# Will this change to a Trainium2 kernel pass its check?

The kernel runs 3 model parts in a row (ditl, mixerb, mamba370) on the 8 cores of one Trainium2 chip. It is written with Tile and Bass and kept as a source tree under src/, which a build step joins into one file. The check builds it, runs it in the instruction-level simulator with the race detector on, and compares the outputs with a reference. The source before the change passes.

## The change

~~~diff
--- a/src/common/owner.py
+++ b/src/common/owner.py
@@ -1,8 +1,8 @@
 from typing import NamedTuple
 from src.common.arena import Buf
 from src.common.pe import accumulate
+from src.common.roles import OWN
 from src.common.types import ALU, BF16, CORES, F32, P
-OWN = P // CORES
 GQ = CORES
 Q = 4
 class Rows(NamedTuple):
--- a/src/common/roles.py
+++ b/src/common/roles.py
@@ -1,16 +1,29 @@
 import numpy as np
 from concourse import bass
-from src.common.types import CORES, F32, P
+from src.common.arena import Buf
+from src.common.types import ALU, BF16, CORES, F32, P
 GROUPS, QUARTERS = 2, 4
+OWN = P // CORES
 ALL = ("core_a", "core_b", "hbm")
 GROUP = "core_a"
 QUARTER = ("core_b", "hbm")
-def load_mask(k):
-    rows = np.zeros((CORES, P, GROUPS), np.float32)
+def bufs(first, last):
+    return [
+        Buf("roles", (GROUPS + OWN,), F32, first, last),
+        Buf("group_ident", (GROUPS, P), BF16, first, last),
+        Buf("own_pick", (GROUPS, GROUPS * OWN), BF16, first, last),
+    ]
+def load(k):
+    table = np.zeros((CORES, P, GROUPS + OWN), np.float32)
     for core in range(CORES):
-        rows[core, :, core // QUARTERS] = 1.0
-    table = k.nc.inline_tensor(rows, name="group_masks")
-    out = k.sb["group_mask"]
-    k.nc.sync.dma_start(out=out[:], in_=table[bass.ds(k.mine, 1), :, :].rearrange("o p g -> (o p) g"))
-    return out
+        table[core, :, core // QUARTERS] = 1.0
+        table[core, core * OWN + np.arange(OWN), GROUPS + np.arange(OWN)] = 1.0
+    rows = k.nc.inline_tensor(table, name="core_roles")
+    return [("roles", rows[bass.ds(k.mine, 1), :, :].rearrange("o p c -> (o p) c"))]
+def matrices(k):
+    nc, sb, roles = k.nc, k.sb, k.sb["roles"]
+    nc.gpsimd.memset(sb["own_pick"][:], 0.0)
+    for g in range(GROUPS):
+        nc.gpsimd.tensor_scalar(sb["group_ident"][:, g, :], k.const.ident[:], roles[:, g : g + 1], None, ALU.mult)
+        nc.gpsimd.tensor_copy(sb["own_pick"][:, g, g * OWN : (g + 1) * OWN], roles[:, GROUPS:])
 
--- a/src/ditl/modulation.py
+++ b/src/ditl/modulation.py
@@ -1,5 +1,7 @@
 from src.common.owner import OWN, Q
 from src.common.pe import fold_bias
+from src.common.project import OWNED, WIDTH
+from src.common.roles import GROUPS
 from src.common.types import ACT, ALU, CORES, P
 from src.ditl.config import HALVES, MODS, TILES
 def activate(k, cols):
@@ -52,8 +54,14 @@
     nc, sb = k.nc, k.sb
     for n in ("att", "ff"):
         nc.gpsimd.tensor_tensor(sb[f"ditl_gated_{n}"][:], sb[f"ditl_bias_{n}"][:], sb[f"ditl_gate_{n}"][:], ALU.mult)
-    for half in HALVES:
-        nc.gpsimd.tensor_tensor(sb[f"ditl_x1_{half}"][:], sb[f"ditl_x_own_{half}"][:], sb["ditl_gated_att"][:], ALU.add)
+    for half, first in HALVES.items():
+        bank = k.ps.take((WIDTH,))
+        for g in range(GROUPS):
+            x = sb[f"ditl_x{first // P + g}"]
+            for q in range(Q):
+                out = bank[q * OWNED : (q + 1) * OWNED, :]
+                nc.tensor.matmul(out, lhsT=sb["own_pick"][:, g, :], rhs=x[:, q * WIDTH : (q + 1) * WIDTH], start=g == 0, stop=g == 1)
+        nc.vector.tensor_tensor(sb[f"ditl_x1_{half}"][:], bank[:], sb["ditl_gated_att"][:], ALU.add)
 def shift(k, cols):
     fold_bias(k, k.sb["ditl_up_bias"], k.sb["ditl_w_up"], k.sb["ditl_up_shift"], cols["b_up"])
 
--- a/src/ditl/plan.py
+++ b/src/ditl/plan.py
@@ -11,7 +11,7 @@
 OWNED = 2 * owner.OWN
 def bufs(start):
     one = [
-        *(Buf(f"ditl_x{i}", (D,), BF16, start, "ditl_norm") for i in range(4)),
+        *(Buf(f"ditl_x{i}", (D,), BF16, start, "ditl_attn") for i in range(4)),
         Buf("ditl_xhat", (4, D), BF16, "ditl_norm", "ditl_norm"),
         Buf("ditl_w_mod0", (TILES, MODS[0]), BF16, start, "ditl_norm"),
         Buf("ditl_w_mod1", (TILES, MODS[1]), BF16, start, "ditl_attn"),
@@ -44,7 +44,6 @@
             Buf(f"ditl_mix_{half}", (2, P), BF16, "ditl_attn", "ditl_proj"),
             Buf(f"ditl_mixT_{half}", (CORES, OWNED), BF16, "ditl_attn", "ditl_ffn"),
             Buf(f"ditl_mix_in_{half}", (CORES, OWNED), BF16, start, "ditl_ffn"),
-            Buf(f"ditl_x_own_{half}", (256,), BF16, start, "ditl_proj"),
             Buf(f"ditl_x1_{half}", (256,), F32, "ditl_attn", LAST),
             Buf(f"ditl_xhat1_{half}", (256,), BF16, "ditl_proj", LAST),
             Buf(f"ditl_h1T_{half}", (TILES, OWNED), BF16, "ditl_proj", LAST),
@@ -72,8 +71,6 @@
     bias = k.ins["ditl_b_mod"][my_mods(k, step)].rearrange("(o n) -> o n", o=1)
     loads = [(f"ditl_b_mod{step}", [(k.sb[f"ditl_b_mod{step}"][:1, :], bias)])]
     return loads + [(f"ditl_w_mod{step}", tiled(k.ins["ditl_w_mod"][:, my_mods(k, step)]))]
-def own_rows(k, tile):
-    return k.ins["ditl_x"][bass.ds(k.mine * owner.OWN + tile * P, owner.OWN), :]
 def early_loads(k):
     return [(f"ditl_x{i}", k.ins["ditl_x"][i * P : (i + 1) * P, :]) for i in range(4)]
 def qkv_loads(k):
@@ -85,13 +82,6 @@
     wide = lambda view, n: view.to_broadcast([view.shape[0], n, 256])
     loads.append(("ditl_bias_att", [(att[:], wide(chunks["ditl_b_o"], quarter))]))
     loads.append(("ditl_bias_ff", [(ff[g * 64 : (g + 1) * 64, :], wide(chunks["ditl_b_down"], owner.OWN)) for g in range(2)]))
-    for half, first in HALVES.items():
-        tile, parts = k.sb[f"ditl_x_own_{half}"], []
-        for q in range(owner.Q):
-            for g in range(2):
-                at = q * quarter + g * owner.OWN
-                parts.append((tile[at : at + owner.OWN, :], own_rows(k, first // P + g)[:, q * 256 : (q + 1) * 256]))
-        loads.append((f"ditl_x_own_{half}", parts))
     return loads
 def late_loads(k, *names):
     return [(f"ditl_{n}", tiled(k.ins[f"ditl_{n}"])) for n in names]
--- a/src/mamba370/plan.py
+++ b/src/mamba370/plan.py
@@ -17,6 +17,8 @@
         Buf("mamba_rows", (HEADS,), BF16, always, "mamba_in"),
         Buf("mamba_per_head", (3, HEADS), F32, start, "mamba_ssd"),
         Buf("mamba_skip", (2, P), BF16, start, "mamba_ssd"),
+        Buf("mamba_tap_rows", (2 * CHANNELS,), BF16, always, "mamba_in"),
+        Buf("mamba_tap_cols", (4, TAPS), F32, start, "mamba_in"),
         Buf("mamba_taps", (4 * TAPS, P), BF16, start, "mamba_ssd"),
         Buf("mamba_xhat", (2, UNIQUE * P), BF16, "mamba_norm", "mamba_norm"),
         Buf("mamba_hT", (UNIQUE, 256), BF16, "mamba_norm", "mamba_ssd"),
@@ -41,12 +43,11 @@
     ]
 INBOXES = ["mamba_y_in", "mamba_all"]
 def vectors(k):
-    mine, taps = bass.ds(k.mine * CHANNELS, CHANNELS), k.ins["mamba370_taps"]
-    out = {}
-    for j in range(TAPS):
-        out[f"tap{j}v"] = taps[j : j + 1, mine].rearrange("o (n p) -> (o n) p", p=P)
-        out[f"tap{j}pg"] = taps[j : j + 1, INNER:].rearrange("o (n p) -> (o n) p", p=P)
-    return out | {"g_a": rows_of(k.ins["mamba370_g_a"]), "g_o": rows_of(k.ins["mamba370_g_o"])}
+    return {n: rows_of(k.ins[f"mamba370_{n}"]) for n in ("g_a", "g_o")}
+def tap_loads(k):
+    rows, taps = k.sb["mamba_tap_rows"], k.ins["mamba370_taps"]
+    own = bass.ds(k.mine * CHANNELS, CHANNELS)
+    return [("mamba_tap_rows", [(rows[:TAPS, :CHANNELS], taps[:, own]), (rows[:TAPS, CHANNELS:], taps[:, INNER:])])]
 def loads(k):
     w, u = k.sb["mamba_w"], k.ins["mamba370_w_u"]
     own = bass.ds(k.mine * CHANNELS, CHANNELS)
--- a/src/mamba370/weights.py
+++ b/src/mamba370/weights.py
@@ -1,5 +1,5 @@
-from src.common.pe import diagonal, pick
-from src.common.types import ACT, ALU, P
+from src.common.pe import diagonal, pick, transpose
+from src.common.types import ACT, ALU, BF16, P
 from src.mamba370.config import HEAD, HEADS, TAPS, TILES, UNIQUE
 from src.mamba370.plan import ROW_VECTORS
 def fold_gain(k, cols, tiles):
@@ -11,12 +11,14 @@
             nc.vector.scalar_tensor_tensor(eff[:, c, :], w[:, r, :], g[:, r : r + 1], eff[:, c, :], ALU.mult, ALU.add)
 def half_gain(k, cols):
     k.nc.gpsimd.tensor_scalar(k.sb["mamba_half_gain"][:], cols["g_o"], 0.5, None, ALU.mult)
-def taps(k, cols):
-    d = k.sb["mamba_taps"]
-    for j in range(TAPS):
-        for i in range(4):
-            col = cols[f"tap{j}v"][:, i : i + 1] if i < 2 else cols[f"tap{j}pg"][:, i - 2 : i - 1]
-            diagonal(k, d[:, 4 * i + j, :], col, 0.5)
+def taps(k):
+    rows, cols, bank = k.sb["mamba_tap_rows"], k.sb["mamba_tap_cols"], k.ps.take((4, TAPS), BF16)
+    for i in range(4):
+        transpose(k, bank[:, i, :], rows[:TAPS, i * P : (i + 1) * P])
+    k.nc.vector.tensor_copy(cols[:], bank[:])
+    for i in range(4):
+        for j in range(TAPS):
+            diagonal(k, k.sb["mamba_taps"][:, 4 * i + j, :], cols[:, i, j : j + 1], 0.5)
 def heads(k):
     nc, out, bank = k.nc, k.sb["mamba_per_head"], k.ps.take((3, HEADS))
     nc.scalar.preload_act_table_set("natural_log_exp_and_others")
--- a/src/schedule.py
+++ b/src/schedule.py
@@ -1,15 +1,12 @@
 from contextlib import ExitStack
 from concourse import mybir
-from src.common import consts, layout
-from src.common.arena import Buf
+from src.common import consts, layout, roles
 from src.common.columns import Columns
 from src.common.columns import bufs as column_bufs
 from src.common.exchange import Link
 from src.common.kernel import Kernel
 from src.common.pe import warm
-from src.common.roles import load_mask
 from src.common.stream import Stream
-from src.common.types import BF16, F32, P
 from src.ditl import ffn, modulation, norm_in, proj, qkv
 from src.ditl import plan as ditl
 from src.ditl.attention import Attention
@@ -25,9 +22,8 @@
 BY_HAND = {mybir.EngineType.PE, mybir.EngineType.Activation, mybir.EngineType.DVE, mybir.EngineType.Pool}
 def plan():
     first, last = STAGES[0], STAGES[-1]
-    roles = [Buf("group_mask", (2,), F32, first, last), Buf("group_ident", (2, P), BF16, first, last)]
-    late = column_bufs("late", 60, "ditl_norm", "ditl_ffn", last)
-    shared = [*consts.bufs(first, last), *layout.bufs(first, last), *roles, *late]
+    late = column_bufs("late", 44, "ditl_mod", "ditl_ffn", last)
+    shared = [*consts.bufs(first, last), *layout.bufs(first, last), *roles.bufs(first, last), *late]
     return [*shared, *ditl.bufs(first), *mixer.bufs(first, ("ditl_attn", "ditl_proj")), *mamba.bufs(first, "ditl_ffn")]
 def run(tc, ins, outs):
     with ExitStack() as stack:
@@ -42,20 +38,22 @@
         first_layer(k, cols)
         second_layer(k)
         third_layer(k)
-def small_loads(k):
+def small_loads(k, part):
+    if part == 0:
+        k.late = Columns(k, "late", mixer.vectors(k.ins) | mamba.vectors(k))
+        k.stream.feed(k.late.loads, k.nc.scalar)
+        return
     for name in ("mixerb_bias_rows", "mamba_rows"):
         k.nc.gpsimd.memset(k.sb[name][:], 0.0)
-    k.stream.feed(ditl.small_loads(k))
-    k.mask = load_mask(k)
-    k.late = Columns(k, "late", mixer.vectors(k.ins) | mamba.vectors(k))
-    k.stream.feed(mixer.row_loads(k, "mixerb_bias_rows", [k.ins[n] for n in mixer.BIASES]))
-    k.stream.feed(mixer.row_loads(k, "mamba_rows", [k.ins[f"mamba370_{n}"] for n in mamba.ROW_VECTORS]))
-    k.stream.feed(k.late.loads)
+    k.stream.feed(ditl.small_loads(k), k.nc.scalar)
+    k.stream.feed(mixer.row_loads(k, "mixerb_bias_rows", [k.ins[n] for n in mixer.BIASES]), k.nc.scalar)
+    k.stream.feed(mixer.row_loads(k, "mamba_rows", [k.ins[f"mamba370_{n}"] for n in mamba.ROW_VECTORS]), k.nc.scalar)
 def first_layer(k, cols):
     at = k.sb.enter
     at("ditl_mod")
     cols.turn()
     modulation.activate(k, cols)
+    small_loads(k, 0)
     at("ditl_norm")
     banks = norm_in.banks(k)
     warm(k, 4)
@@ -67,14 +65,16 @@
         norm_in.rows(k, t)
         norm_in.turn(k, t, banks)
         warm(k, 3)
+    small_loads(k, 1)
     qkv.prepare(k)
     k.lay = layout.Layout(k)
     modulation.selectors(k)
+    roles.matrices(k)
     warm(k, 6)
     modulation.first_norm(k)
     k.stream.feed(ditl.mod_loads(k, 1))
+    k.stream.feed(roles.load(k) + mamba.tap_loads(k))
     k.stream.feed(ditl.late_loads(k, "w_o", "w_up", "w_down"))
-    small_loads(k)
     norm_in.modulate(k, banks)
     at("ditl_qkv")
     qkv.keys(k, cols)
@@ -127,8 +127,6 @@
         mlps["crit"].down(2 * g + 1, "v")
         mlps["crit"].send(g)
     k.late.turn()
-    for g in range(2):
-        k.nc.vector.tensor_scalar(k.sb["group_ident"][:, g, :], k.const.ident[:], k.mask[:, g : g + 1], None, consts.ALU.mult)
     ends["rest"].product()
     ends["rest"].sum()
     token.column_sums(k, 0)
@@ -146,7 +144,7 @@
     ffn.Mlp(k, "crit").store(HALVES["crit"])
     at("mixerb_channel0")
     channel.norm(k, 0, banks, late, lambda: warm(k, 8))
-    channel.mlp_part(k, 0, lambda: weights.taps(k, late))
+    channel.mlp_part(k, 0, lambda: weights.taps(k))
     rest.up(0)
     k.end.residual()
     token.column_sums(k, 1)
~~~

## Review

The diff moves several loads to other queues, replaces ditl_x_own tiles by a selection matmul and places roles.matrices before roles.load in first_layer. First question: in which order does src/schedule.py issue loads and stages?

~~~text
$ cat -n src/schedule.py | sed -n '1,80p'
1	from contextlib import ExitStack
2	from concourse import mybir
3	from src.common import consts, layout
4	from src.common.arena import Buf
5	from src.common.columns import Columns
6	from src.common.columns import bufs as column_bufs
7	from src.common.exchange import Link
8	from src.common.kernel import Kernel
9	from src.common.pe import warm
10	from src.common.roles import load_mask
11	from src.common.stream import Stream
12	from src.common.types import BF16, F32, P
13	from src.ditl import ffn, modulation, norm_in, proj, qkv
14	from src.ditl import plan as ditl
15	from src.ditl.attention import Attention
16	from src.ditl.config import FFN, HALVES
17	from src.mamba370 import in_proj, out_proj, ssd, weights
18	from src.mamba370 import norm_in as mamba_norm
19	from src.mamba370 import plan as mamba
20	from src.mixerb import channel, token
21	from src.mixerb import plan as mixer
22	from src.mixerb import rows as mixer_rows
23	STAGES = ["start", *ditl.STAGES, *mixer.STAGES, *mamba.STAGES, "end"]
24	SENDS = 26
25	BY_HAND = {mybir.EngineType.PE, mybir.EngineType.Activation, mybir.EngineType.DVE, mybir.EngineType.Pool}
26	def plan():
27	    first, last = STAGES[0], STAGES[-1]
28	    roles = [Buf("group_mask", (2,), F32, first, last), Buf("group_ident", (2, P), BF16, first, last)]
29	    late = column_bufs("late", 60, "ditl_norm", "ditl_ffn", last)
30	    shared = [*consts.bufs(first, last), *layout.bufs(first, last), *roles, *late]
31	    return [*shared, *ditl.bufs(first), *mixer.bufs(first, ("ditl_attn", "ditl_proj")), *mamba.bufs(first, "ditl_ffn")]
32	def run(tc, ins, outs):
33	    with ExitStack() as stack:
34	        k = Kernel(tc, ins, outs, stack, plan(), STAGES)
35	        k.link = Link(k, stack, [*ditl.INBOXES, *mixer.INBOXES, *mamba.INBOXES], SENDS)
36	        stack.enter_context(tc.manual_schedule(engines=BY_HAND))
37	        k.const, k.stream = consts.Consts(k), Stream(k)
38	        cols = Columns(k, "ditl", ditl.vectors(k))
39	        k.stream.feed(cols.loads, k.nc.scalar)
40	        k.stream.feed(ditl.mod_loads(k, 0))
41	        k.stream.feed(ditl.early_loads(k))
42	        first_layer(k, cols)
43	        second_layer(k)
44	        third_layer(k)
45	def small_loads(k):
46	    for name in ("mixerb_bias_rows", "mamba_rows"):
47	        k.nc.gpsimd.memset(k.sb[name][:], 0.0)
48	    k.stream.feed(ditl.small_loads(k))
49	    k.mask = load_mask(k)
50	    k.late = Columns(k, "late", mixer.vectors(k.ins) | mamba.vectors(k))
51	    k.stream.feed(mixer.row_loads(k, "mixerb_bias_rows", [k.ins[n] for n in mixer.BIASES]))
52	    k.stream.feed(mixer.row_loads(k, "mamba_rows", [k.ins[f"mamba370_{n}"] for n in mamba.ROW_VECTORS]))
53	    k.stream.feed(k.late.loads)
54	def first_layer(k, cols):
55	    at = k.sb.enter
56	    at("ditl_mod")
57	    cols.turn()
58	    modulation.activate(k, cols)
59	    at("ditl_norm")
60	    banks = norm_in.banks(k)
61	    warm(k, 4)
62	    mod = modulation.product(k, 0)
63	    modulation.send(k, 0, mod)
64	    k.stream.feed(ditl.qkv_loads(k), behind=k.link.last_send)
65	    warm(k, 6)
66	    for t in range(4):
67	        norm_in.rows(k, t)
68	        norm_in.turn(k, t, banks)
69	        warm(k, 3)
70	    qkv.prepare(k)
71	    k.lay = layout.Layout(k)
72	    modulation.selectors(k)
73	    warm(k, 6)
74	    modulation.first_norm(k)
75	    k.stream.feed(ditl.mod_loads(k, 1))
76	    k.stream.feed(ditl.late_loads(k, "w_o", "w_up", "w_down"))
77	    small_loads(k)
78	    norm_in.modulate(k, banks)
79	    at("ditl_qkv")
80	    qkv.keys(k, cols)
~~~

The printed lines show roles.matrices would stand before first_norm at line 74 and roles.load after mod_loads at line 75. Hazards so far: reading roles before its load, lifetimes in the arena, and PSUM banks. Next: what does k.stream.feed do with a load and its queue?

~~~text
$ cat -n src/common/stream.py | sed -n '1,60p'
1	from src.common.order import hold
2	from src.common.types import P
3	RING = 28
4	LOADED = 16
5	def tiled(tensor):
6	    return tensor.rearrange("(n p) m -> p n m", p=P)
7	class Stream:
8	    def __init__(self, k):
9	        self.k, self.at = k, 0
10	        self.ring = [k.tc.alloc_semaphore(f"stream{i}") for i in range(RING)]
11	    def _turn(self):
12	        self.at += 1
13	        return self.ring[(self.at - 1) % RING]
14	    def feed(self, loads, queue=None, behind=None):
15	        queue = queue or self.k.nc.sync
16	        for name, src in loads:
17	            tile, done, sem = self.k.sb[name], {}, self._turn()
18	            parts = src if isinstance(src, list) else [(tile[:], src)]
19	            with self.k.tc.tile_critical(name=f"load_{name}", done=done) as section:
20	                for out, view in parts:
21	                    queue.dma_start(out=out, in_=view).then_inc(sem, LOADED)
22	                done[sem, LOADED * len(parts)] = [tile[:]]
23	            if behind is not None:
24	                hold(self.k, section, behind, "the send before is through")
~~~

The order of roles.matrices and roles.load is known from src/schedule.py and the diff. This look asks how src/common/arena.py places tiles, when a tile is opened, and what k.sb.enter and k.sb[name] do.

~~~text
$ cat -n src/common/arena.py | sed -n '1,80p'
1	from typing import NamedTuple
2	from src.common.types import P, SIZE
3	ROOM = 196 * 1024
4	class Buf(NamedTuple):
5	    name: str
6	    shape: tuple
7	    dtype: object
8	    first: str
9	    last: str
10	    @property
11	    def bytes(self):
12	        n = SIZE[self.dtype]
13	        for d in self.shape:
14	            n *= d
15	        return -(-n // 64) * 64
16	def pack(bufs, stages):
17	    when = {s: i for i, s in enumerate(stages)}
18	    span = {b.name: (when[b.first], when[b.last]) for b in bufs}
19	    placed, at = [], {}
20	    for b in sorted(bufs, key=lambda b: (span[b.name][0] - span[b.name][1], span[b.name][0], -b.bytes)):
21	        lo, hi = span[b.name]
22	        assert lo <= hi, b
23	        busy = sorted((at[o.name], at[o.name] + o.bytes) for o in placed if span[o.name][0] <= hi and lo <= span[o.name][1])
24	        spot = 0
25	        for start, end in busy:
26	            if spot + b.bytes <= start:
27	                break
28	            spot = max(spot, end)
29	        at[b.name] = spot
30	        placed.append(b)
31	    top = max(at[b.name] + b.bytes for b in bufs)
32	    assert top <= ROOM, f"the plan needs {top} bytes of a partition"
33	    return at
34	class Arena:
35	    def __init__(self, pool, bufs, stages):
36	        self.pool = pool
37	        self.bufs = {b.name: b for b in bufs}
38	        assert len(self.bufs) == len(bufs), "two buffers share a name"
39	        self.at = pack(bufs, stages)
40	        self.tiles = {}
41	        self.when = {s: i for i, s in enumerate(stages)}
42	        self.now = 0
43	    def enter(self, stage):
44	        assert self.when[stage] >= self.now, f"{stage} comes too late"
45	        self.now = self.when[stage]
46	    def __getitem__(self, name):
47	        b = self.bufs[name]
48	        assert self.when[b.first] <= self.now <= self.when[b.last], f"{name} is not planned for stage {self.now}"
49	        if name not in self.tiles:
50	            self.tiles[name] = self.pool.tile([P, *b.shape], b.dtype, name=name, tag=name, offset=self.at[name])
51	        return self.tiles[name]
~~~

This look asks where group_ident and the stages after ditl_norm are used in the later part of src/schedule.py.

~~~text
$ cat -n src/schedule.py | sed -n '78,157p'
78	    norm_in.modulate(k, banks)
79	    at("ditl_qkv")
80	    qkv.keys(k, cols)
81	    qkv.queries(k, cols, "crit", "v")
82	    at("ditl_attn")
83	    crit, rest = Attention(k, "crit"), Attention(k, "rest")
84	    crit.scores(0)
85	    crit.scores(1)
86	    qkv.values(k)
87	    crit.maxima(0)
88	    crit.maxima(1)
89	    qkv.queries(k, cols, "rest", "a")
90	    crit.weights(0)
91	    crit.weights(1)
92	    mod = modulation.product(k, 1)
93	    crit.values(0)
94	    modulation.send(k, 1, mod)
95	    crit.values(1)
96	    crit.turn("v", cols["b_v"])
97	    proj.send(k, "crit")
98	    k.stream.feed(mixer.loads(k, 0)[:-1], behind=k.link.last_send)
99	    rest.scores(0)
100	    rest.scores(1)
101	    rest.maxima(0)
102	    rest.weights(0)
103	    rest.maxima(1)
104	    modulation.spread(k)
105	    modulation.residuals(k)
106	    rest.weights(1)
107	    at("ditl_proj")
108	    ends = {half: proj.Finish(k, half) for half in HALVES}
109	    ends["crit"].product()
110	    ends["crit"].sum()
111	    ends["crit"].norm()
112	    ends["crit"].turn()
113	    k.stream.feed(mixer.loads(k, 0)[-1:] + mixer.loads(k, 1)[:-1], behind=k.link.last_send)
114	    ends["crit"].residual()
115	    rest.values(0)
116	    rest.values(1)
117	    rest.turn("a", cols["b_v"])
118	    modulation.shift(k, cols)
119	    warm(k, 2)
120	    at("ditl_ffn")
121	    mlps = {half: ffn.Mlp(k, half) for half in HALVES}
122	    for f in range(4):
123	        mlps["crit"].up(f)
124	    proj.send(k, "rest", k.landed)
125	    for g in range(2):
126	        mlps["crit"].down(2 * g, "a")
127	        mlps["crit"].down(2 * g + 1, "v")
128	        mlps["crit"].send(g)
129	    k.late.turn()
130	    for g in range(2):
131	        k.nc.vector.tensor_scalar(k.sb["group_ident"][:, g, :], k.const.ident[:], k.mask[:, g : g + 1], None, consts.ALU.mult)
132	    ends["rest"].product()
133	    ends["rest"].sum()
134	    token.column_sums(k, 0)
135	    own = mlps["crit"].finish()
136	    mixer_rows.send_moments(k, own[:], k.lay.average3, k.sb["ditl_stat"], k.sb["ditl_stats"])
137	    k.stream.feed(mixer.loads(k, 1)[-1:] + mamba.loads(k), behind=k.link.last_send)
138	    ends["rest"].norm()
139	    warm(k, 8)
140	    k.rest, k.end = mlps["rest"], ends["rest"]
141	def second_layer(k):
142	    at, late, rest = k.sb.enter, k.late, k.rest
143	    at("mixerb_token0")
144	    banks = token.run(k, 0, mixer_rows.all_rows(k, FFN["crit"].name, 768), mixer_rows.row_stats(k, "ditl_stats"), late)
145	    k.end.turn(k.landed)
146	    ffn.Mlp(k, "crit").store(HALVES["crit"])
147	    at("mixerb_channel0")
148	    channel.norm(k, 0, banks, late, lambda: warm(k, 8))
149	    channel.mlp_part(k, 0, lambda: weights.taps(k, late))
150	    rest.up(0)
151	    k.end.residual()
152	    token.column_sums(k, 1)
153	    rest.up(1)
154	    mixer_rows.between_blocks(k)
155	    k.stream.feed(mamba.out_loads(k), behind=k.link.last_send)
156	    rest.up(2)
157	    rest.up(3)
~~~

The stream issues each DMA at its place in program order with its semaphore, and the arena allocates a tile at first use with no fill. roles is first used by roles.matrices. Does lib/concourse treat a tile read with no earlier write in a special way?

~~~text
$ grep -rnE 'uninit|unwritten|never written|not written|before (it|being) (is )?writ|without.*writ|read_before|poison|stale' lib/concourse
(library or docs, not printed)
~~~

The grep of lib/concourse pointed to line 176 of timeline_sim.py for a setting on reads of unset memory and to owned_host_bytes_rust.pyi lines 28 to 36 for a 0xFF fill. The arena does not fill a tile, so the order of write and read decides the roles hazard. The Stream code showed that feed issues DMAs at the place where it is called. This look asks where src/ names group_mask, group_ident, load_mask, k.mask and ditl_x_own, so that the readers are known.

~~~text
$ grep -rnE 'group_mask|group_ident|load_mask|k\.mask|x_own|GROUP_|roles|own_rows|OWNED|WIDTH' src
src/ditl/config.py:2:from src.common.roles import ALL
src/ditl/plan.py:11:OWNED = 2 * owner.OWN
src/ditl/plan.py:45:            Buf(f"ditl_mixT_{half}", (CORES, OWNED), BF16, "ditl_attn", "ditl_ffn"),
src/ditl/plan.py:46:            Buf(f"ditl_mix_in_{half}", (CORES, OWNED), BF16, start, "ditl_ffn"),
src/ditl/plan.py:47:            Buf(f"ditl_x_own_{half}", (256,), BF16, start, "ditl_proj"),
src/ditl/plan.py:50:            Buf(f"ditl_h1T_{half}", (TILES, OWNED), BF16, "ditl_proj", LAST),
src/ditl/plan.py:51:            Buf(f"ditl_h1T_all_{half}", (CORES, TILES, OWNED), BF16, start, "mixerb_channel1"),
src/ditl/plan.py:75:def own_rows(k, tile):
src/ditl/plan.py:89:        tile, parts = k.sb[f"ditl_x_own_{half}"], []
src/ditl/plan.py:93:                parts.append((tile[at : at + owner.OWN, :], own_rows(k, first // P + g)[:, q * 256 : (q + 1) * 256]))
src/ditl/plan.py:94:        loads.append((f"ditl_x_own_{half}", parts))
src/ditl/modulation.py:56:        nc.gpsimd.tensor_tensor(sb[f"ditl_x1_{half}"][:], sb[f"ditl_x_own_{half}"][:], sb["ditl_gated_att"][:], ALU.add)
src/mixerb/config.py:2:from src.common.roles import GROUP, QUARTER
src/mixerb/token.py:2:from src.common.roles import GROUPS
src/mixerb/token.py:34:        mine = [(sb["group_ident"][:, g, :], x[:, g, part]) for g in range(GROUPS)]
src/schedule.py:10:from src.common.roles import load_mask
src/schedule.py:28:    roles = [Buf("group_mask", (2,), F32, first, last), Buf("group_ident", (2, P), BF16, first, last)]
src/schedule.py:30:    shared = [*consts.bufs(first, last), *layout.bufs(first, last), *roles, *late]
src/schedule.py:49:    k.mask = load_mask(k)
src/schedule.py:131:        k.nc.vector.tensor_scalar(k.sb["group_ident"][:, g, :], k.const.ident[:], k.mask[:, g : g + 1], None, consts.ALU.mult)
src/common/project.py:3:WIDTH = 256
src/common/project.py:4:OWNED = P // Q
src/common/project.py:6:    bank = k.ps.take((WIDTH,))
src/common/project.py:10:            out, rhs = bank[q * OWNED : (q + 1) * OWNED, :], w[:, 0, q * WIDTH : (q + 1) * WIDTH]
src/common/roles.py:8:def load_mask(k):
src/common/roles.py:12:    table = k.nc.inline_tensor(rows, name="group_masks")
src/common/roles.py:13:    out = k.sb["group_mask"]
src/mamba370/config.py:1:from src.common.roles import ALL
src/mamba370/config.py:11:WIDTH = 772
src/mamba370/plan.py:4:from src.common.project import OWNED
src/mamba370/plan.py:5:from src.common.project import WIDTH as WIDTH_OUT
src/mamba370/plan.py:8:from src.mamba370.config import CHANNELS, D, DT, HEADS, INNER, PG, TAPS, TILES, UNIQUE, V, WIDTH, Z
src/mamba370/plan.py:13:        Buf("mamba_w", (TILES, WIDTH), BF16, start, "mixerb_channel1"),
src/mamba370/plan.py:14:        Buf("mamba_w_eff", (UNIQUE, WIDTH), BF16, "mixerb_token1", "mamba_ssd"),
src/mamba370/plan.py:34:        Buf("mamba_y", (CORES, 2, OWNED), BF16, "mamba_ssd", "mamba_out"),
src/mamba370/plan.py:35:        Buf("mamba_y_in", (CORES, 2, OWNED), BF16, always, "end"),
src/mamba370/plan.py:36:        Buf("mamba_y_gained", (CORES, 2, OWNED), BF16, "mamba_out", "mamba_out"),
src/mamba370/plan.py:37:        Buf("mamba_squares", (CORES, 2, OWNED), F32, "mamba_out", "mamba_out"),
src/mamba370/plan.py:38:        Buf("mamba_res", (WIDTH_OUT,), BF16, "mamba_norm", "mamba_out"),
src/mamba370/plan.py:39:        Buf("mamba_own", (WIDTH_OUT,), BF16, "mamba_out", "end"),
(45 lines in all)
~~~

The src/ grep listed the WIDTH and OWNED lines of src/common/project.py and the reader of group_ident at src/mixerb/token.py line 34. This look asks how PSUM banks are taken and in which file k.ps is set.

~~~text
$ grep -rnE 'ps\.take|def take|self\.ps|k\.ps|keep_psum|bufs=' src
src/ditl/proj.py:27:            turned = k.ps.take((P,), BF16)
src/ditl/norm_in.py:7:    return [k.ps.take((2, ROWS), BF16) for _ in range(TILES // 2)]
src/ditl/attention.py:23:        k, out = self.k, self.k.ps.take((2, HEAD + 2))
src/ditl/attention.py:32:        k, bank = self.k, self.k.ps.take((2, P), BF16)
src/ditl/qkv.py:12:    sb, bank = k.sb, k.ps.take((ROWS,))
src/ditl/qkv.py:17:    sb, bank = k.sb, k.ps.take((256,))
src/ditl/qkv.py:23:    sb, bank = k.sb, k.ps.take((4, P))
src/ditl/modulation.py:12:    bank, n = k.ps.take((MODS[step],)), MODS[step]
src/ditl/modulation.py:40:        bank = k.ps.take((256,))
src/ditl/modulation.py:45:    bank = k.ps.take((4, 4))
src/mixerb/token.py:12:    bank = k.ps.take((TOKEN_HIDDEN,))
src/mixerb/token.py:26:            bank = k.ps.take((384,))
src/mixerb/token.py:33:        banks.append(k.ps.take((384,)))
src/common/owner.py:32:    inbox, bank = k.sb[f"{rows.name}_parts"], k.ps.take((rows.chunk,))
src/common/owner.py:49:    bank, out = k.ps.take((2,)), k.small(2, "row_moments")
src/common/banks.py:6:    def take(self, shape, dtype=F32):
src/common/banks.py:7:        return self.pool.tile([P, *shape], dtype, name="bank", tag="bank", bufs=COUNT, offset=0)
src/common/mlp.py:4:    bank = k.ps.take((hid.shape[2],))
src/common/mlp.py:9:    bank = k.ps.take((part.stop - part.start,))
src/common/project.py:6:    bank = k.ps.take((WIDTH,))
src/common/project.py:15:    high, low = (k.scratch.tile([P, n], BF16, name=s, tag=s, bufs=2) for s in ("step_high", "step_low"))
src/common/project.py:18:    bank = k.ps.take((n,))
src/common/project.py:23:    bank = k.ps.take((x.shape[-1],))
src/common/consts.py:34:        raw = k.scratch.tile([P, P], F32, name="mask32", tag="mask32", bufs=2)
src/common/consts.py:35:        low = k.scratch.tile([P, P], F32, name="mask32", tag="mask32", bufs=2)
src/common/columns.py:19:        bank = k.ps.take((P,), BF16)
src/common/layout.py:23:        same = k.scratch.tile([P, 3, OWN], BF16, name="same", tag="same", bufs=1)
src/common/layout.py:38:        row = k.scratch.tile([P, P // Q], BF16, name="row", tag="row", bufs=1)
src/common/pe.py:9:    bank = k.ps.take((512,))
src/common/pe.py:22:        bank = k.ps.take((n, P), BF16)
src/common/pe.py:31:    bank = k.ps.take((n,))
src/common/softmax.py:6:        s = k.ps.take((512,))
src/common/softmax.py:11:    less = k.scratch.tile([P, 2, P], BF16, name="less", tag="less", bufs=4)
src/common/softmax.py:19:        s = k.ps.take((2, 256))
src/common/kernel.py:7:        self.sb = Arena(stack.enter_context(tc.sbuf_pool(name="arena", bufs=1)), bufs, stages)
src/common/kernel.py:8:        self.scratch = stack.enter_context(tc.sbuf_pool(name="scratch", bufs=4))
src/common/kernel.py:9:        self.ps = Banks(stack.enter_context(tc.psum_pool(name="banks", bufs=1)))
src/mamba370/in_proj.py:8:    hT, w, bank = k.sb["mamba_hT"], k.sb["mamba_w_eff"], k.ps.take((2, HEADS))
src/mamba370/in_proj.py:27:    nc, a, upto, bank = k.nc, k.sb["mamba_adt"], k.const.upto, k.ps.take((2, HEADS))
src/mamba370/in_proj.py:32:    run, rows = k.ps.take((384,)), k.sb["mamba_run"]
(50 lines in all)
~~~

PSUM banks come from src/common/banks.py line 7 by one tag. This look asks for the lifetimes, views and loading lists in lines 1 to 80 of src/ditl/plan.py, to weigh the hazards of ditl_x and the removed tile.

~~~text
$ cat -n src/ditl/plan.py | sed -n '1,80p'
1	from concourse import bass
2	from src.common import owner
3	from src.common.arena import Buf
4	from src.common.columns import bufs as column_bufs
5	from src.common.columns import rows_of
6	from src.common.stream import tiled
7	from src.common.types import BF16, CORES, F32, P
8	from src.ditl.config import D, FFN, HALVES, HEAD, HEADS, HIDDEN, MODS, ROWS, TILES
9	STAGES = ["ditl_mod", "ditl_norm", "ditl_qkv", "ditl_attn", "ditl_proj", "ditl_ffn"]
10	LAST = "mamba_out"
11	OWNED = 2 * owner.OWN
12	def bufs(start):
13	    one = [
14	        *(Buf(f"ditl_x{i}", (D,), BF16, start, "ditl_norm") for i in range(4)),
15	        Buf("ditl_xhat", (4, D), BF16, "ditl_norm", "ditl_norm"),
16	        Buf("ditl_w_mod0", (TILES, MODS[0]), BF16, start, "ditl_norm"),
17	        Buf("ditl_w_mod1", (TILES, MODS[1]), BF16, start, "ditl_attn"),
18	        *(Buf(f"ditl_b_mod{i}", (n,), BF16, start, "ditl_attn") for i, n in enumerate(MODS)),
19	        *column_bufs("ditl", 15, start, "ditl_mod", LAST),
20	        Buf("ditl_act", (TILES,), BF16, "ditl_mod", "ditl_attn"),
21	        *(Buf(f"ditl_mod_out{i}", (n,), (F32, BF16)[i], "ditl_mod", "ditl_attn") for i, n in enumerate(MODS)),
22	        Buf("ditl_mod0", (CORES, TILES), F32, start, "ditl_norm"),
23	        Buf("ditl_mod1", (MODS[1],), BF16, start, "ditl_attn"),
24	        Buf("ditl_norm0", (2, TILES), F32, "ditl_norm", "ditl_norm"),
25	        Buf("ditl_gain1", (TILES,), F32, "ditl_attn", LAST),
26	        Buf("ditl_select", (2, 2, P), BF16, start, "ditl_proj"),
27	        *(Buf(f"ditl_gate_{n}", (256,), F32, "ditl_attn", LAST) for n in ("att", "ff")),
28	        *(Buf(f"ditl_bias_{n}", (256,), BF16, start, LAST) for n in ("att", "ff")),
29	        *(Buf(f"ditl_gated_{n}", (256,), F32, "ditl_attn", LAST) for n in ("att", "ff")),
30	        Buf("ditl_up_shift", (TILES,), BF16, "ditl_attn", "ditl_ffn"),
31	        Buf("ditl_up_bias", (HIDDEN // P,), F32, "ditl_attn", LAST),
32	        *(Buf(f"ditl_w_{n}", (TILES, P), BF16, start, "ditl_attn") for n in "qkv"),
33	        Buf("ditl_hT", (TILES, ROWS), BF16, "ditl_norm", "ditl_attn"),
34	        Buf("ditl_qT", (HEADS, ROWS), BF16, start, "ditl_proj"),
35	        Buf("ditl_kT", (ROWS,), BF16, "ditl_qkv", "ditl_proj"),
36	        Buf("ditl_v", (HEADS, 4, HEAD + 2), BF16, start, "ditl_proj"),
37	        Buf("ditl_w_o", (TILES, D), BF16, start, "ditl_ffn"),
38	        Buf("ditl_w_up", (TILES, HIDDEN), BF16, start, "mixerb_channel1"),
39	        Buf("ditl_w_down", (HIDDEN // P, D), BF16, start, "mixerb_channel1"),
40	    ]
41	    for half in HALVES:
42	        one += [
43	            Buf(f"ditl_pT_{half}", (HEADS, 4, 256), BF16, "ditl_attn", "ditl_proj"),
44	            Buf(f"ditl_mix_{half}", (2, P), BF16, "ditl_attn", "ditl_proj"),
45	            Buf(f"ditl_mixT_{half}", (CORES, OWNED), BF16, "ditl_attn", "ditl_ffn"),
46	            Buf(f"ditl_mix_in_{half}", (CORES, OWNED), BF16, start, "ditl_ffn"),
47	            Buf(f"ditl_x_own_{half}", (256,), BF16, start, "ditl_proj"),
48	            Buf(f"ditl_x1_{half}", (256,), F32, "ditl_attn", LAST),
49	            Buf(f"ditl_xhat1_{half}", (256,), BF16, "ditl_proj", LAST),
50	            Buf(f"ditl_h1T_{half}", (TILES, OWNED), BF16, "ditl_proj", LAST),
51	            Buf(f"ditl_h1T_all_{half}", (CORES, TILES, OWNED), BF16, start, "mixerb_channel1"),
52	            Buf(f"ditl_hid_{half}", (HIDDEN // P, 256), BF16, "ditl_ffn", LAST),
53	            Buf(f"ditl_x1_sums_{half}", (256,), F32, "ditl_proj", LAST),
54	            *owner.bufs(FFN[half], start, "ditl_ffn", {"crit": "mixerb_token0", "rest": LAST}[half]),
55	        ]
56	    return one + [Buf("ditl_stat", (2,), F32, "ditl_ffn", "end"), Buf("ditl_stats", (CORES, 2), F32, start, "end")]
57	INBOXES = ["ditl_mod0", "ditl_mod1", "ditl_stats"]
58	for h in HALVES:
59	    INBOXES += [f"ditl_mix_in_{h}", f"ditl_h1T_all_{h}", *owner.inboxes(FFN[h])]
60	def my_mods(k, i):
61	    return bass.ds(k.mine * MODS[i] + i * 2 * D, MODS[i])
62	def vectors(k):
63	    ins = k.ins
64	    return {
65	        "cond": ins["ditl_cond"].rearrange("o (n p) -> (o n) p", p=P),
66	        "b_q": rows_of(ins["ditl_b_q"]),
67	        "b_k": rows_of(ins["ditl_b_k"]),
68	        "b_v": rows_of(ins["ditl_b_v"]),
69	        "b_up": rows_of(ins["ditl_b_up"]),
70	    }
71	def mod_loads(k, step):
72	    bias = k.ins["ditl_b_mod"][my_mods(k, step)].rearrange("(o n) -> o n", o=1)
73	    loads = [(f"ditl_b_mod{step}", [(k.sb[f"ditl_b_mod{step}"][:1, :], bias)])]
74	    return loads + [(f"ditl_w_mod{step}", tiled(k.ins["ditl_w_mod"][:, my_mods(k, step)]))]
75	def own_rows(k, tile):
76	    return k.ins["ditl_x"][bass.ds(k.mine * owner.OWN + tile * P, owner.OWN), :]
77	def early_loads(k):
78	    return [(f"ditl_x{i}", k.ins["ditl_x"][i * P : (i + 1) * P, :]) for i in range(4)]
79	def qkv_loads(k):
80	    return [(f"ditl_w_{n}", k.ins[f"ditl_w_{n}"].rearrange("(p c) n -> p c n", c=TILES)) for n in "kqv"]
~~~

The new residuals function uses own_pick and a bank from k.ps. This look asks which tiles and engines the code of src/ditl/modulation.py uses around it.

~~~text
$ cat -n src/ditl/modulation.py | sed -n '1,62p'
1	from src.common.owner import OWN, Q
2	from src.common.pe import fold_bias
3	from src.common.types import ACT, ALU, CORES, P
4	from src.ditl.config import HALVES, MODS, TILES
5	def activate(k, cols):
6	    nc, cond = k.nc, cols["cond"]
7	    th, twice = k.small(TILES, "tanh"), k.small(TILES, "twice")
8	    nc.scalar.activation(th[:], cond, ACT.Tanh, scale=0.5)
9	    nc.vector.scalar_tensor_tensor(twice[:], th[:], 1.0, cond, ALU.add, ALU.mult)
10	    nc.vector.tensor_scalar(k.sb["ditl_act"][:], twice[:], 0.5, None, ALU.mult)
11	def product(k, step):
12	    bank, n = k.ps.take((MODS[step],)), MODS[step]
13	    for c in range(TILES):
14	        k.nc.tensor.matmul(bank[:1, :n], lhsT=k.sb["ditl_act"][:, c : c + 1], rhs=k.sb[f"ditl_w_mod{step}"][:, c, :], start=c == 0, stop=c == TILES - 1)
15	    return bank
16	def send(k, step, bank):
17	    out = k.sb[f"ditl_mod_out{step}"]
18	    k.nc.vector.tensor_tensor(out[:1, :], bank[:1, :], k.sb[f"ditl_b_mod{step}"][:1, :], ALU.add)
19	    pattern, sizes = ("R o (p c) -> S (o p) R c", {"p": 32}) if step == 0 else ("R o c -> S (R o) c", {})
20	    k.link.gather(k.sb[f"ditl_mod{step}"][: 32 if step == 0 else CORES], out[:1, :], pattern, **sizes)
21	def first_norm(k):
22	    nc, sb = k.nc, k.sb
23	    both, inbox = sb["ditl_norm0"], sb["ditl_mod0"]
24	    for r in range(4):
25	        k.landed = nc.vector.tensor_copy(both[32 * r : 32 * (r + 1), :, :], inbox[:32, r::4, :])
26	    nc.vector.tensor_scalar(both[:, 1, :], both[:, 1, :], 1.0, None, ALU.add)
27	def selectors(k):
28	    sel, ident = k.sb["ditl_select"], k.const.ident
29	    k.nc.gpsimd.memset(sel[:CORES], 0.0)
30	    for i, gate in enumerate((0, 3)):
31	        for q in range(Q):
32	            row = 2 * gate + q // 2
33	            order = ("b (q g t) -> b g q t", "b (g q t) -> b g q t")[i]
34	            out = sel[:CORES, i, q % 2, :].rearrange(order, g=2, q=Q)[:, :, q, :]
35	            wide = ident[:CORES, row : row + 1].unsqueeze(2).to_broadcast([CORES, 2, OWN])
36	            k.nc.gpsimd.tensor_copy(out, wide)
37	def spread(k):
38	    nc, sb, rows = k.nc, k.sb, k.sb["ditl_mod1"]
39	    for i, n in enumerate(("att", "ff")):
40	        bank = k.ps.take((256,))
41	        for half in range(2):
42	            part = rows[:CORES, half * 256 : (half + 1) * 256]
43	            nc.tensor.matmul(bank[:], lhsT=sb["ditl_select"][:CORES, i, half, :], rhs=part, start=half == 0, stop=half == 1)
44	        nc.scalar.copy(sb[f"ditl_gate_{n}"][:], bank[:])
45	    bank = k.ps.take((4, 4))
46	    for c in range(4):
47	        nc.tensor.matmul(bank[:, c, :], lhsT=rows[:CORES, c * P : (c + 1) * P], rhs=k.const.ident[:CORES, 2:6], start=True, stop=True)
48	    both = bank[:].rearrange("p c (i h) -> p i h c", i=2)
49	    nc.scalar.copy(sb["ditl_up_shift"][:].rearrange("p (h c) -> p h c", h=2), both[:, 0])
50	    nc.vector.tensor_scalar(sb["ditl_gain1"][:].rearrange("p (h c) -> p h c", h=2), both[:, 1], 1.0, None, ALU.add)
51	def residuals(k):
52	    nc, sb = k.nc, k.sb
53	    for n in ("att", "ff"):
54	        nc.gpsimd.tensor_tensor(sb[f"ditl_gated_{n}"][:], sb[f"ditl_bias_{n}"][:], sb[f"ditl_gate_{n}"][:], ALU.mult)
55	    for half in HALVES:
56	        nc.gpsimd.tensor_tensor(sb[f"ditl_x1_{half}"][:], sb[f"ditl_x_own_{half}"][:], sb["ditl_gated_att"][:], ALU.add)
57	def shift(k, cols):
58	    fold_bias(k, k.sb["ditl_up_bias"], k.sb["ditl_w_up"], k.sb["ditl_up_shift"], cols["b_up"])
~~~

The diff shows own_pick to be built only from roles. Line 176 of lib/concourse/timeline_sim.py sets check_uninitialized_reads. This look asks which lines of the interpreter, lib/concourse/bass_interp.py, use memory checks named uninitialized or a finite check.

~~~text
$ grep -rnE '[Uu]ninit|require_finite|require_nnan|check_uninit' lib/concourse/bass_interp.py
(library or docs, not printed)
~~~

The plan lines give shapes by names. This look asks for the values of D, HIDDEN, MODS, ROWS and the rest in src, so that the memory that ditl_x takes beyond ditl_norm can be weighed.

~~~text
$ grep -rnE '^[A-Z_, ]+ = ' src
src/ditl/config.py:4:ROWS, D, TILES = 512, 1024, 1024 // P
src/ditl/config.py:5:HEADS, HEAD = 2, 64
src/ditl/config.py:6:HIDDEN = 4096 // 8
src/ditl/config.py:7:MODS = (256, 512)
src/ditl/config.py:8:EPS = 1e-6
src/ditl/config.py:9:SHARDS = {
src/ditl/config.py:14:HALVES = {"crit": 256, "rest": 0}
src/ditl/config.py:15:FFN = {half: Rows(f"ditl_ffn_{half}", D, 256) for half in HALVES}
src/ditl/plan.py:9:STAGES = ["ditl_mod", "ditl_norm", "ditl_qkv", "ditl_attn", "ditl_proj", "ditl_ffn"]
src/ditl/plan.py:10:LAST = "mamba_out"
src/ditl/plan.py:11:OWNED = 2 * owner.OWN
src/ditl/plan.py:57:INBOXES = ["ditl_mod0", "ditl_mod1", "ditl_stats"]
src/ditl/ffn.py:5:PIECES = [(g, slice(n, n + 512)) for g in range(2) for n in (0, 512)]
src/ditl/qkv.py:5:HALF = [slice(0, HEAD), slice(HEAD, P)]
src/mixerb/config.py:4:ROWS, D, TILES = 256, 768, 768 // P
src/mixerb/config.py:5:TOKEN_HIDDEN = 384
src/mixerb/config.py:6:HIDDEN = 3072 // 4
src/mixerb/config.py:7:EPS = 1e-6
src/mixerb/config.py:8:BLOCKS = 2
src/mixerb/config.py:9:ROWS_OUT = (Rows("mixerb0", D, 192, everyone=False), Rows("mixerb1", D, 256, everyone=False))
src/mixerb/config.py:10:PARTS = (slice(0, 384), slice(384, 768))
src/mixerb/config.py:11:SHARDS = {}
src/mixerb/plan.py:7:STAGES = [f"mixerb_{s}{b}" for b in range(BLOCKS) for s in ("token", "channel")]
src/mixerb/plan.py:8:BIASES = [f"mixerb_b_{s}" for b in range(BLOCKS) for s in (f"t{b}", f"c{b}down")]
src/mixerb/plan.py:37:INBOXES = [name for b in range(BLOCKS) for name in (*owner.inboxes(ROWS_OUT[b]), f"mixerb_stats{b}")]
src/schedule.py:23:STAGES = ["start", *ditl.STAGES, *mixer.STAGES, *mamba.STAGES, "end"]
src/schedule.py:24:SENDS = 26
src/schedule.py:25:BY_HAND = {mybir.EngineType.PE, mybir.EngineType.Activation, mybir.EngineType.DVE, mybir.EngineType.Pool}
src/common/owner.py:5:OWN = P // CORES
src/common/owner.py:6:GQ = CORES
src/common/owner.py:7:Q = 4
src/common/arena.py:3:ROOM = 196 * 1024
src/common/banks.py:2:COUNT = 8
src/common/stream.py:3:RING = 28
src/common/stream.py:4:LOADED = 16
src/common/order.py:2:_WAIT = mybir.DependencyInfo(mybir.DependencyClass.Sync, mybir.DependencyReason.DATA)
src/common/project.py:3:WIDTH = 256
src/common/project.py:4:OWNED = P // Q
src/common/consts.py:3:MASKED = -1.0e30
src/common/layout.py:4:STEP = P + OWN
(70 lines in all)
~~~

D is 1024 in DiTL, so keeping four ditl_x tiles adds 8192 bytes to ditl_attn. The Buf line says roles spans start to end, so no other tile shares its bytes. Arena fragmentation was not computed exactly, and the scheduler's treatment of a first read was not found. The run is to show whether the early read of roles decides the outcome.

## Verdict

1. The change replaces the ditl_x_own loads by a matmul with own_pick, which roles.matrices builds on gpsimd from roles.
2. Before, load_mask ran in small_loads (src/schedule.py line 77) and group_ident was made at line 131, so the write came first in program order.
3. Now roles.matrices stands after modulation.selectors (line 72), and roles.load after mod_loads (line 75). src/common/stream.py lines 16 to 22 issue the DMA at that later place; src/common/arena.py line 50 only allocates. The first access to roles is a read. roles lives from the first to the last stage, so its bytes hold no other tile: they are unwritten. This weighs most and fires: bad read, likely on 0xFF fill.
4. ditl_x now lasts to ditl_attn, where residuals reads it: lifetime closed. The 8192 bytes there against the 196 KiB of arena.py line 3 give likely enough room; packing was not computed, so it stays open with little weight.
5. Matmul outputs start at partitions 0, 32, 64 and 96 of one bank, each with start and stop; columns match plan.py line 93. Bank waits among eight slots were not fully worked through: open, low weight.

Forecast: bad read.

## The check

~~~text
tile_stack_ditl_mixerb_mamba370.py: 40 modules, 1474 lines
E   concourse.bass_interp.WorkerFailure: Worker process crashed during simulation: 1 (exit code 1), 2 (exit code 1), 3 (exit code 1), 4 (exit code 1), 6 (exit code 1), 7 (exit code 1), 8 (exit code 1)
E   Worker 1 raised RuntimeError: Attempt to read data for sbuf tensor roles_427 (id: 91) accessed memory that's uninitialized [len(self.mem_ids) = 271]
E   caused by RuntimeError: in instruction I-431: OpDebugInfo(OpDebugInfoData { op_name: None, tensorizer_id: None, filename: Some("tile_stack_ditl_mixerb_mamba370.py"), lineno: Some(127), bass_funcname: Some("common_roles__matrices"), kernel_name: Some("test_tile_stack_ditl_mixerb_mamba370:timed_kernel"), 
E   (The other workers' errors are in this exception's `raised`, and on stderr.)
1 failed
~~~

## Finding the cause

The verdict is confirmed: the check stops at a read of roles in common_roles__matrices. This look asks at which lines matrices and load stand in the changed src/schedule.py and what stands before modulation.residuals.

~~~text
$ cat -n src/schedule.py | sed -n '50,108p'
50	    k.stream.feed(mixer.row_loads(k, "mamba_rows", [k.ins[f"mamba370_{n}"] for n in mamba.ROW_VECTORS]), k.nc.scalar)
51	def first_layer(k, cols):
52	    at = k.sb.enter
53	    at("ditl_mod")
54	    cols.turn()
55	    modulation.activate(k, cols)
56	    small_loads(k, 0)
57	    at("ditl_norm")
58	    banks = norm_in.banks(k)
59	    warm(k, 4)
60	    mod = modulation.product(k, 0)
61	    modulation.send(k, 0, mod)
62	    k.stream.feed(ditl.qkv_loads(k), behind=k.link.last_send)
63	    warm(k, 6)
64	    for t in range(4):
65	        norm_in.rows(k, t)
66	        norm_in.turn(k, t, banks)
67	        warm(k, 3)
68	    small_loads(k, 1)
69	    qkv.prepare(k)
70	    k.lay = layout.Layout(k)
71	    modulation.selectors(k)
72	    roles.matrices(k)
73	    warm(k, 6)
74	    modulation.first_norm(k)
75	    k.stream.feed(ditl.mod_loads(k, 1))
76	    k.stream.feed(roles.load(k) + mamba.tap_loads(k))
77	    k.stream.feed(ditl.late_loads(k, "w_o", "w_up", "w_down"))
78	    norm_in.modulate(k, banks)
79	    at("ditl_qkv")
80	    qkv.keys(k, cols)
81	    qkv.queries(k, cols, "crit", "v")
82	    at("ditl_attn")
83	    crit, rest = Attention(k, "crit"), Attention(k, "rest")
84	    crit.scores(0)
85	    crit.scores(1)
86	    qkv.values(k)
87	    crit.maxima(0)
88	    crit.maxima(1)
89	    qkv.queries(k, cols, "rest", "a")
90	    crit.weights(0)
91	    crit.weights(1)
92	    mod = modulation.product(k, 1)
93	    crit.values(0)
94	    modulation.send(k, 1, mod)
95	    crit.values(1)
96	    crit.turn("v", cols["b_v"])
97	    proj.send(k, "crit")
98	    k.stream.feed(mixer.loads(k, 0)[:-1], behind=k.link.last_send)
99	    rest.scores(0)
100	    rest.scores(1)
101	    rest.maxima(0)
102	    rest.weights(0)
103	    rest.maxima(1)
104	    modulation.spread(k)
105	    modulation.residuals(k)
106	    rest.weights(1)
107	    at("ditl_proj")
108	    ends = {half: proj.Finish(k, half) for half in HALVES}
~~~

The order of matrices and load decides the cause. This look asks which gpsimd instructions src/ holds, so that a place for the matrices can be chosen.

~~~text
$ grep -rnE gpsimd src
src/ditl/ffn.py:27:        last = nc.vector if self.half == "crit" else nc.gpsimd
src/ditl/qkv.py:9:        nc.gpsimd.memset(q[HALF[1 - h], h, :], 0.0)
src/ditl/qkv.py:10:        nc.gpsimd.memset(v[:, h, :, HEAD:], 1.0)
src/ditl/modulation.py:31:    k.nc.gpsimd.memset(sel[:CORES], 0.0)
src/ditl/modulation.py:38:            k.nc.gpsimd.tensor_copy(out, wide)
src/ditl/modulation.py:56:        nc.gpsimd.tensor_tensor(sb[f"ditl_gated_{n}"][:], sb[f"ditl_bias_{n}"][:], sb[f"ditl_gate_{n}"][:], ALU.mult)
src/mixerb/rows.py:24:    nc.gpsimd.tensor_tensor(sb["mixerb_stat1"][:, 1:2], m[:, 0:1], k.const.half[:, :1], ALU.pow)
src/mixerb/token.py:10:    nc.gpsimd.memset(chosen[:], 0.0)
src/mixerb/token.py:11:    nc.gpsimd.memset(chosen[:, row : row + 1], 1.0)
src/schedule.py:47:        k.nc.gpsimd.memset(k.sb[name][:], 0.0)
src/common/norm.py:17:    nc.gpsimd.tensor_tensor(out, shifted[:rows, :], k.const.half[:rows, :n], ALU.pow)
src/common/norm.py:23:    nc.gpsimd.tensor_tensor(out[:], negated[:], rstd[:], ALU.mult)
src/common/owner.py:57:    k.nc.gpsimd.tensor_tensor(out, var[:], k.const.half[:, :1], ALU.pow)
src/common/project.py:16:    k.nc.gpsimd.tensor_copy(high[:], x)
src/common/project.py:17:    k.nc.gpsimd.tensor_sub(low[:], x, high[:])
src/common/consts.py:27:        nc.gpsimd.affine_select(out=self.ident32[:], in_=self.ones32[:], pattern=[[-1, P]], compare_op=ALU.is_equal, fill=0.0, base=0, channel_multiplier=1)
src/common/consts.py:40:                nc.gpsimd.tensor_copy(self.decay_pick[:64, h, :], wide) if row == h else nc.gpsimd.tensor_tensor(
src/common/consts.py:43:        nc.gpsimd.memset(self.upto[:], 1.0)
src/common/consts.py:44:        nc.gpsimd.memset(self.mask[:], 0.0)
src/common/consts.py:45:        nc.gpsimd.memset(raw[:], 0.0)
src/common/consts.py:47:        nc.gpsimd.affine_select(out=low[:], in_=self.ones32[:], fill=0.0, **keep)
src/common/consts.py:48:        nc.gpsimd.affine_select(out=raw[:], in_=raw[:], fill=MASKED, **keep)
src/common/consts.py:49:        nc.gpsimd.tensor_copy(self.upto[:, :P], low[:])
src/common/consts.py:51:            nc.gpsimd.tensor_copy(self.mask[:, block * P : (block + 1) * P], raw[:])
src/common/layout.py:21:            nc.gpsimd.memset(t[:], 0.0)
src/common/layout.py:29:        nc.gpsimd.tensor_copy(self.all[:].rearrange("p (b c) -> p b c", c=STEP)[:, :, :OWN], spread(0, GQ))
src/common/layout.py:33:            nc.gpsimd.tensor_copy(blocks[:, :, :OWN], spread(1 + g, Q))
src/common/layout.py:35:            nc.gpsimd.tensor_scalar(self.average4[:, half].rearrange("p (q t) -> p q t", t=OWN), spread(1 + g, Q), 0.25, None, ALU.mult)
src/common/layout.py:36:            nc.gpsimd.tensor_copy(self.to_sums[:, half], ident.rearrange("p (q g t) -> p g q t", g=2, t=OWN)[:, g])
src/common/layout.py:37:            nc.gpsimd.tensor_copy(self.from_sums[:].rearrange("p (q g t) -> p g q t", g=2, t=OWN)[:, g], ident[:, half])
src/common/layout.py:41:        nc.gpsimd.tensor_scalar(self.average_rows[:].rearrange("p (q r) -> p q r", q=Q), wide, 0.25, None, ALU.mult)
src/common/layout.py:44:        nc.gpsimd.tensor_scalar(third[:], last[:], -4.0 / 3.0, 4.0 / 3.0, ALU.mult, ALU.add)
src/common/layout.py:45:        nc.gpsimd.tensor_scalar(self.average3[:], self.average4[:], third[:], None, ALU.mult)
src/common/roles.py:25:    nc.gpsimd.memset(sb["own_pick"][:], 0.0)
src/common/roles.py:27:        nc.gpsimd.tensor_scalar(sb["group_ident"][:, g, :], k.const.ident[:], roles[:, g : g + 1], None, ALU.mult)
src/common/roles.py:28:        nc.gpsimd.tensor_copy(sb["own_pick"][:, g, g * OWN : (g + 1) * OWN], roles[:, GROUPS:])
src/mamba370/weights.py:13:    k.nc.gpsimd.tensor_scalar(k.sb["mamba_half_gain"][:], cols["g_o"], 0.5, None, ALU.mult)
src/mamba370/weights.py:34:    nc.gpsimd.memset(k.sb["mamba_uT"][:, :, 0:4], 0.0)
src/mamba370/weights.py:35:    nc.gpsimd.memset(k.sb["mamba_v"][:], 0.0)
src/mamba370/weights.py:36:    nc.gpsimd.memset(k.sb["mamba_run"][:], 0.0)
~~~

The lines show roles.matrices at line 72, roles.load at line 76, and spread and residuals at lines 104 and 105. Grep shows Pool work in residuals on ditl_gate and ditl_bias tiles. The run is to show whether building the matrices just before modulation.spread cures the uninitialized read, and whether another fault lies behind it.

The message names roles as uninitialized in common_roles__matrices. In src/schedule.py the change puts roles.matrices(k) at line 72 and feeds roles.load(k) at line 76. So the tensor_scalar and tensor_copy of src/common/roles.py lines 27 and 28 have no write of roles ahead of them in the kernel's text, and gpsimd reads bytes that no DMA has filled. The inserted call at line 72 sets it off: before the change, load_mask wrote group_mask in small_loads, ahead of its reader. The matrices are wanted first by modulation.residuals at line 105, so they can be built after the load, in ditl_attn, next to other Pool work there.

~~~diff
--- a/src/schedule.py
+++ b/src/schedule.py
@@ -69,7 +69,6 @@
     qkv.prepare(k)
     k.lay = layout.Layout(k)
     modulation.selectors(k)
-    roles.matrices(k)
     warm(k, 6)
     modulation.first_norm(k)
     k.stream.feed(ditl.mod_loads(k, 1))
@@ -101,6 +100,7 @@
     rest.maxima(0)
     rest.weights(0)
     rest.maxima(1)
+    roles.matrices(k)
     modulation.spread(k)
     modulation.residuals(k)
     rest.weights(1)
~~~

The build likely passes, the read of roles should wait for its DMA, and own_pick and group_ident should hold the right values before residuals and the token mixer read them. The check likely passes; a remaining fault would likely show in the tap transposes or the memory plan.

~~~text
tile_stack_ditl_mixerb_mamba370.py: 40 modules, 1474 lines
Relative error of output 0 in the simulator: 2.487e-03
Relative error of output 1 in the simulator: 4.958e-03
Relative error of output 2 in the simulator: 6.605e-03
1 passed
~~~

The fix was run again with one part left out at a time (lines of the changed kernel):
- src/schedule.py:72: needed; without it: E   concourse.bass_interp.WorkerFailure: Worker process crashed during simulation: 2 (exit code 1), 4 (exit code 1), 5 (exit code 1), 7 (exit code 1), 8 (exit code 1)
- src/schedule.py:104: needed; without it: E   AssertionError: Releasing unallocated Tile BassTileRelease(name='I-2489', opcode='TileRelease', engine=EngineType.SP, debug=OpDebugInfo(op_name=None, tensorizer_id=None, filename='

## Why

In the changed src/schedule.py, first_layer calls roles.matrices(k) at line 72 and feeds roles.load(k) to the stream at line 76. The gpsimd instructions at lines 27 and 28 of src/common/roles.py read the tile roles, and no write of it stands ahead of them. The check stopped with "uninitialized" for sbuf tensor roles_427 in common_roles__matrices. With the call moved to just before modulation.spread(k), after the load, the check passed. With the call at line 72 left in and the later call kept, workers crashed again; the printed line names no tensor for that run. In these runs the kernel failed where the reader of the role table was written ahead of its load, and passed where the load came first, as load_mask precedes the group_ident products in the source before the change.

Read before the verdict: src/schedule.py:1-80, src/common/stream.py:1-60, src/common/arena.py:1-80, src/schedule.py:78-157, src/ditl/plan.py:1-80, src/ditl/modulation.py:1-62.
